# Will this change to a Trainium2 kernel pass its check?

The kernel runs 3 model parts in a row (pythia1b, helium, granmoe) on the 8 cores of one Trainium2 chip. It is written with Tile and Bass and kept as a source tree under src/, which a build step joins into one file. The check builds it, runs it in the instruction-level simulator with the race detector on, and compares the outputs with a reference. The source before the change passes.

## The change

~~~diff
--- a/src/helium/fold.py
+++ b/src/helium/fold.py
@@ -1,13 +1,17 @@
-from src.common import evacuate, fold
-from src.helium.config import ROWS
+from src.common.names import ALU
+from src.common.order import wait
 from src.pythia1b.config import LATE
-def tile(k, s, j):
-    p = k.he
-    bank = k.banks.next(s)
-    res = k.py.own[LATE][j]
-    done = fold.parts(k, bank, bank.f[:, 0:ROWS], [p.recv[:, r, j, :] for r in range(8)])
-    there = evacuate.add_tensor(k, bank, done, p.own[j][:], bank.f[:, 0:ROWS], res[:])
-    s.frees(done, p.recv)
-    s.frees(there, p.own[j], res)
+def tiles(k, s):
+    nc, p = k.nc, k.he
+    add = lambda out, a, b, after=None: k.dve.up(nc.vector.tensor_tensor(out=out, in0=a, in1=b, op=ALU.add), after=after)
+    m = add(p.total[:], p.recv[:, 0], p.recv[:, 1])
+    for r in range(2, 8):
+        m = add(p.total[:], p.total[:], p.recv[:, r], m)
+    s.frees(m, p.recv)
+    wait(nc.vector, m)
+    for j in range(2):
+        res = k.py.own[LATE][j]
+        there = add(p.own[j][:], p.total[:, j], res[:])
+        s.frees(there, p.own[j], res, p.total)
     return there
 
--- a/src/helium/gate.py
+++ b/src/helium/gate.py
@@ -22,17 +22,15 @@
     k.mark["g", f % 2] = there
     s.frees(there, p.hid[f], g, u, p.root)
     s.frees(b, g)
-def emit(k, s, gains, squares, which):
+def products(k, s, f, gains=None):
     p = k.he
+    bank = k.banks.next(s)
+    half(k, s, bank, p.w_gate, f, 0, gains)
+    up = half(k, s, bank, p.w_up, f, ROWS)
+    s.frees(up, p.w_gate[f // 4], p.w_up[f // 4], *p.h)
+    return bank, up
+def tiles(k, s, which, root):
     for f in which:
-        bank = k.banks.next(s)
-        half(k, s, bank, p.w_gate, f, 0, gains if f == 0 else None)
-        if f == 0:
-            next(squares), next(squares)
-        up = half(k, s, bank, p.w_up, f, ROWS)
-        if f == 0:
-            next(squares), next(squares)
-            k.mark["root"] = next(squares)
-        finish(k, s, bank, f, up, k.mark["root"])
-    s.frees(up, p.w_gate[f // 4], p.w_up[f // 4], *p.h)
+        bank, up = products(k, s, f)
+        finish(k, s, bank, f, up, root)
 
--- a/src/helium/norm.py
+++ b/src/helium/norm.py
@@ -1,5 +1,5 @@
 from src.common import rms
-from src.common.names import ACT
+from src.common.names import ACT, ALU, AX
 from src.common.order import wait
 from src.helium.config import EPS, K, ROWS
 def gains(k, s):
@@ -11,17 +11,26 @@
     return marks
 def squares(k, s):
     nc, p = k.nc, k.he
-    bank = k.banks.next(s)
-    read = [None, None]
+    read, total = [None, None], None
     for c in range(4):
         j, r = divmod(4 * c, 8)
         wait(nc.scalar, read[c % 2])
         there = k.act.up(nc.scalar.activation(out=p.sq[c % 2][:], in_=k.py.y[j][:, r:r + 4, :], func=ACT.Square))
         s.frees(there, k.py.y[j])
-        if c == 0:
-            wait(nc.tensor, bank.free)
-        read[c % 2] = rms.add_squares(k, bank.f[:, 0:ROWS], [p.sq[c % 2][:, i, :] for i in range(4)], c == 0, c == 3, there)
-        yield None
-    s.frees(read[1], *p.sq)
-    yield rms.inverse_root(k, bank, read[1], bank.f[:, 0:ROWS], p.root[:], 128 * K, k.use(k.eps)[:, 0:1], ACT.Silu)
+        wait(nc.vector, there, total)
+        part = p.acc[:, min(c, 1), :]
+        read[c % 2] = k.dve.up(nc.vector.tensor_reduce(out=part, in_=p.sq[c % 2][:].rearrange("p r t -> p t r"), axis=AX.X, op=ALU.add))
+        if c:
+            out = p.acc[:, 0, :] if c < 3 else p.sums[:]
+            total = k.dve.up(nc.vector.tensor_tensor(out=out, in0=p.acc[:, 0, :], in1=part, op=ALU.add), after=read[c % 2])
+    s.frees(total, *p.sq, p.acc)
+    return total
+def root(k, s, total):
+    p = k.he
+    bank = k.banks.next(s)
+    done = rms.add_squares(k, bank.f[:, 0:ROWS], [p.sums[:]], True, True, bank.free, total)
+    s.frees(done, p.sums)
+    there = rms.inverse_root(k, bank, done, bank.f[:, 0:ROWS], p.root[:], 128 * K, k.use(k.eps)[:, 0:1], ACT.Silu)
+    s.frees(there, p.root)
+    return there
 
--- a/src/helium/plan.py
+++ b/src/helium/plan.py
@@ -11,6 +11,9 @@
         self.u = [a("early", 57856 + 768 * i, f"u{i}", [P, ROWS], F32, (8, 8)) for i in range(2)]
         self.root = a("early", 59392, "root", [P, ROWS], F32, (8, 8))
         self.sq = [a("hm", 9216 + 1536 * i, f"sq{i}", [P, 4, ROWS], BF, (8, 8)) for i in range(2)]
+        self.acc = a("small", 9472, "h_acc", [P, 2, ROWS], F32, (8, 8))
+        self.sums = a("small", 11008, "h_sums", [P, ROWS], BF, (8, 8))
+        self.total = a("early", 11264, "h_total", [P, 2, ROWS], F32, (10, 10))
         self.h = [a("part", 6144 + 3072 * j, f"h{j}", [P, 8, ROWS], BF, (8, 8)) for j in range(2)]
         self.hid = [a("hid", 384 * f, f"h_hid{f}", [P, ROWS], BF, (8, 9)) for f in range(len(FF))]
         self.part = a("part", 6144, "h_part", [P, 16, ROWS], BF, (9, 10))
--- a/src/schedule.py
+++ b/src/schedule.py
@@ -87,9 +87,14 @@
 def helium(k):
     with Section(k) as s:
         gains = helium_norm.gains(k, s)
-        gate.emit(k, s, gains, helium_norm.squares(k, s), range(4))
+        total = helium_norm.squares(k, s)
+        first = [gate.products(k, s, f, None if f else gains) for f in range(3)]
+        root = helium_norm.root(k, s, total)
+        for f, (bank, up) in enumerate(first):
+            gate.finish(k, s, bank, f, up, root)
+        gate.tiles(k, s, (3,), root)
     with Section(k) as s:
-        gate.emit(k, s, None, None, range(4, 7))
+        gate.tiles(k, s, (4, 5, 6), root)
         keys.pad(k, s)
         k.stream.run(s, helium_load.down(k))
         k.stream.run(s, granmoe_load.output(k))
@@ -115,12 +120,11 @@
     with Section(k) as s:
         keys.pairs(k, s, range(12))
         down.tiles(k, s, EARLY, ODD[:2])
-        marks = [helium_fold.tile(k, s, j) for j in range(2)]
-        down.tiles(k, s, EARLY, ODD[2:3])
-        rows.turn(k, s, he.own, he.rows, (0, 1), *marks)
+        there = helium_fold.tiles(k, s)
+        down.tiles(k, s, EARLY, ODD[2:5])
+        rows.turn(k, s, he.own, he.rows, (0, 1), there)
     rows.send(k, he.rows, he.rows)
     with Section(k) as s:
-        down.tiles(k, s, EARLY, ODD[3:5])
         h, squared = granmoe_norm.rows(k, s)
         down.tiles(k, s, EARLY, ODD[5:6])
         root = granmoe_norm.root(k, s, squared)
~~~

## Review

The diff adds three tiles, h_acc, h_sums and h_total, in src/helium/plan.py with hand-given offsets and stages. Which areas, offsets and stage pairs do the neighbouring Helium tiles in that file occupy, and what other lines there bear on these three?

~~~text
$ cat -n src/helium/plan.py | sed -n '1,45p'
1	from src.common.names import BF, F32, P
2	from src.helium.config import FF, K, PARTS, ROWS
3	class Plan:
4	    def __init__(self, k):
5	        a = k.arena.place
6	        self.w_gate = [a("early", at, f"w_gate{i}", [P, K, PARTS[i][1]], BF, (3, 8)) for i, at in enumerate((0, 32768))]
7	        self.w_up = [a("early", at, f"h_w_up{i}", [P, K, PARTS[i][1]], BF, (3, 8)) for i, at in enumerate((16384, 44544))]
8	        self.w_down = [a("mlp", 8192 * (1 + i), f"h_w_down{i}", [P, 2, 2048], BF, (8, 9)) for i in range(3)]
9	        self.w_down.append(a("mlp", 32768, "h_w_down3", [P, 1, 2048], BF, (8, 9)))
10	        self.g = [a("early", 56320 + 768 * i, f"g{i}", [P, ROWS], F32, (8, 8)) for i in range(2)]
11	        self.u = [a("early", 57856 + 768 * i, f"u{i}", [P, ROWS], F32, (8, 8)) for i in range(2)]
12	        self.root = a("early", 59392, "root", [P, ROWS], F32, (8, 8))
13	        self.sq = [a("hm", 9216 + 1536 * i, f"sq{i}", [P, 4, ROWS], BF, (8, 8)) for i in range(2)]
14	        self.h = [a("part", 6144 + 3072 * j, f"h{j}", [P, 8, ROWS], BF, (8, 8)) for j in range(2)]
15	        self.hid = [a("hid", 384 * f, f"h_hid{f}", [P, ROWS], BF, (8, 9)) for f in range(len(FF))]
16	        self.part = a("part", 6144, "h_part", [P, 16, ROWS], BF, (9, 10))
17	        self.recv = a("late", 0, "h_recv", [P, 8, 2, ROWS], BF, (9, 11))
18	        self.last = a("small", 11520, "last_part", [P, 8, 24], BF, (9, 10))
19	        self.last_recv = a("small", 0, "last_recv", [P, 8, 8, 24], BF, (0, 10))
20	        self.own = [a("small", 7680 + 384 * j, f"h_own{j}", [P, ROWS], BF, (10, 11)) for j in range(2)]
21	        self.rows = a("early", 40960, "h_rows", [96, 2, 8, 256], BF, (10, 11))
~~~

h_total shares early with root and g, and h_acc and h_sums share small with h_own and last_part; the plan lines give stage pairs but not the other owners. Following the areas named in the diff, which tiles over the whole of src/ are placed in early or small, at which offsets and for which stages?

~~~text
$ grep -rnE '"(early|small)"' src
src/common/arena.py:6:    "small": 12288,
src/common/arena.py:8:    "early": 61440,
src/pythia1b/plan.py:6:        self.w_k = a("early", 0, "w_k", [P, K, 256], BF, (0, 2))
src/pythia1b/plan.py:7:        self.w_q = a("early", 8192, "w_q", [P, K, 256], BF, (0, 2))
src/pythia1b/plan.py:8:        self.w_v = a("early", 16384, "w_v", [P, K, 256], BF, (0, 2))
src/pythia1b/plan.py:9:        self.x = [a("early", 24576 + 4096 * i, f"x{i}", [P, 2048], BF, (0, 1)) for i in range(3)]
src/pythia1b/plan.py:10:        self.xt = a("early", 36864, "xt", [P, K, ROWS], BF, (1, 2))
src/pythia1b/plan.py:11:        self.ha = a("early", 49152, "ha", [P, K, ROWS], BF, (1, 2))
src/pythia1b/plan.py:35:        self.recv[0] = [a(*at, f"recv0{j}", [P, 8, HALF], BF, life) for j, (at, life) in enumerate(((("att", 2304), (7, 11)), (("early", 8192), (10, 11))))]
src/pythia1b/plan.py:37:        self.own = [[a("small", 6144 + 768 * (1 - h) + 384 * j, f"own{h}{j}", [P, HALF], BF, (5, 11)) for j in range(2)] for h in range(2)]
src/pythia1b/plan.py:38:        self.rows = [a("early", 49152, "rows0", [Q, 2, 8, 256], BF, (10, 11)), a("small", 8448, "rows1", [Q, 2, 1, 256], BF, (6, 11))]
src/granmoe/plan.py:15:        self.kt = a("early", 0, "g_kt", [P, PAIRS, KEYS], BF, (9, 10))
src/granmoe/plan.py:16:        self.y1 = a("early", 14336, "g_y1", [P, K, ROWS], BF, (10, 11))
src/granmoe/plan.py:17:        self.sq = a("early", 14720, "g_sq", [P, K, ROWS], BF, (10, 10))
src/granmoe/plan.py:18:        self.h = a("early", 15104, "g_h", [P, K, ROWS], BF, (10, 10))
src/granmoe/plan.py:19:        self.root = a("early", 15488, "g_root", [P, ROWS], F32, (10, 10))
src/granmoe/plan.py:20:        self.qkv = a("early", 15584, "g_qkv", [P, 2, ROWS], BF, (10, 10))
src/granmoe/plan.py:21:        self.qb = a("early", 15680, "g_qb", [P, PAIRS * 52], BF, (10, 10))
src/granmoe/plan.py:22:        self.vn = a("early", 16928, "g_vn", [ROWS, 64], BF, (10, 10))
src/granmoe/plan.py:23:        self.p = a("early", 17056, "g_p", [48, KEYS], BF, (10, 10))
src/granmoe/plan.py:24:        self.pt = a("early", 17728, "g_pt", [P, 3, 48], BF, (10, 10))
src/granmoe/plan.py:25:        self.mix = a("early", 18016, "g_mix", [P, 2, ROWS], BF, (10, 10))
src/granmoe/plan.py:26:        self.y2 = a("early", 18112, "g_y2", [P, K, ROWS], BF, (11, 11))
src/granmoe/plan.py:27:        self.rows = a("early", 18496, "g_rows", [ROWS, 1024], BF, (11, 11))
src/granmoe/plan.py:28:        self.soft = a("early", 20544, "g_soft", [48, 4], F32, (10, 10))
src/granmoe/plan.py:29:        self.recv = a("small", 3072, "g_recv", [P, 8, 192], BF, (0, 11))
src/helium/plan.py:6:        self.w_gate = [a("early", at, f"w_gate{i}", [P, K, PARTS[i][1]], BF, (3, 8)) for i, at in enumerate((0, 32768))]
src/helium/plan.py:7:        self.w_up = [a("early", at, f"h_w_up{i}", [P, K, PARTS[i][1]], BF, (3, 8)) for i, at in enumerate((16384, 44544))]
src/helium/plan.py:10:        self.g = [a("early", 56320 + 768 * i, f"g{i}", [P, ROWS], F32, (8, 8)) for i in range(2)]
src/helium/plan.py:11:        self.u = [a("early", 57856 + 768 * i, f"u{i}", [P, ROWS], F32, (8, 8)) for i in range(2)]
src/helium/plan.py:12:        self.root = a("early", 59392, "root", [P, ROWS], F32, (8, 8))
src/helium/plan.py:18:        self.last = a("small", 11520, "last_part", [P, 8, 24], BF, (9, 10))
src/helium/plan.py:19:        self.last_recv = a("small", 0, "last_recv", [P, 8, 8, 24], BF, (0, 10))
src/helium/plan.py:20:        self.own = [a("small", 7680 + 384 * j, f"h_own{j}", [P, ROWS], BF, (10, 11)) for j in range(2)]
src/helium/plan.py:21:        self.rows = a("early", 40960, "h_rows", [96, 2, 8, 256], BF, (10, 11))
~~~

The list shows early neighbours recv01 from 8192 and g_y1 from 14336 around h_total at 11264, and rows1 from 8448 and last_part from 11520 around h_acc and h_sums; widths remain open. Following a.place from the plan, does src/common/arena.py refuse overlaps, and how does it treat successive owners of the same bytes?

~~~text
$ cat -n src/common/arena.py | sed -n '1,70p'
1	from concourse import mybir
2	from src.common.names import BF, F32
3	REGIONS = {
4	    "const": 2816,
5	    "late": 12288,
6	    "small": 12288,
7	    "mlp": 73728,
8	    "early": 61440,
9	    "hm": 12288,
10	    "att": 14592,
11	    "hid": 6144,
12	    "part": 12288,
13	    "tail": 4864,
14	}
15	class Arena:
16	    def __init__(self, nc):
17	        self.nc = nc
18	        self.base, at = (nc.sbuf_base + 31) // 32 * 32, 0
19	        self.guard = nc.sbuf_tensor("arena", [128, sum(REGIONS.values())], mybir.dt.uint8)
20	        self.guard.__enter__()
21	        self.start = {}
22	        for name, size in REGIONS.items():
23	            self.start[name] = at
24	            at += size
25	        self.placed = []
26	    def close(self):
27	        self.guard.__exit__(None, None, None)
28	    def place(self, region, at, name, shape, dtype, phases):
29	        size = {BF: 2, F32: 4}[dtype]
30	        for n in shape[1:]:
31	            size *= n
32	        assert at % 32 == 0 and at + size <= REGIONS[region], (name, at, size, REGIONS[region])
33	        lo = self.start[region] + at
34	        for other, a, b, life in self.placed:
35	            if lo < b and a < lo + size:
36	                assert phases[0] > life[1] or life[0] > phases[1], f"{name} {phases} meets {other} {life}"
37	        self.placed.append((name, lo, lo + size, phases))
38	        return self.nc.alloc_sbuf_tensor_at(name, shape, dtype, offset=self.base + lo)
~~~

Arena.place refuses overlapping bytes whose stage spans meet, at lines 33 to 36. Hazards to settle: lost waits on sq, acc, sums and total; the bank holding for three products; root, g, u and hid reuse; the down order. Following wait, imported by the diff, what do wait and frees in src/common/order.py enforce?

~~~text
$ cat -n src/common/order.py | sed -n '1,75p'
1	class Count:
2	    def __init__(self, tc, name):
3	        self.name, self.sem = name, tc.alloc_semaphore(name)
4	        self.n = 0
5	        self.entry = 0
6	        self.seen = {}
7	    def up(self, inst, after=None, by=1):
8	        if after is not None and after[1] > after[0].entry:
9	            inst.wait_op(after[0].sem, after[1] - after[0].entry, "sem-ge")
10	        inst.then_inc(self.sem, by)
11	        self.n += by
12	        return self, self.n
13	def wait(engine, *marks):
14	    for mark in marks:
15	        if mark is None:
16	            continue
17	        count, value = mark
18	        if value > count.entry and value > count.seen.get(engine, 0):
19	            engine.wait_ge(count.sem, value - count.entry)
20	            count.seen[engine] = value
21	class Section:
22	    def __init__(self, k):
23	        self.k, self.done, self.last, self.constants = k, {}, {}, {}
24	    def __enter__(self):
25	        for count in self.k.counts:
26	            count.entry = count.n
27	            count.seen = {}
28	        self.guard = self.k.tc.tile_critical(done=self.done)
29	        self.guard.__enter__()
30	        self.banks = {}
31	        self.k.section = self
32	        return self
33	    def frees(self, mark, *tensors):
34	        count, value = mark
35	        assert value > count.entry, "a mark from before this section"
36	        for t in tensors:
37	            before = self.last.get((t.name, count.name))
38	            self.last[t.name, count.name] = (count, max(value, before[1] if before else 0), t)
39	    def __exit__(self, *exc):
40	        if exc[0] is None:
41	            for bank in self.banks.values():
42	                if bank.free is not None and bank.free[1] > bank.free[0].entry:
43	                    self.frees(bank.free, bank.tensor)
44	            for count, value, t in self.last.values():
45	                self.done.setdefault((count.sem, value - count.entry), []).append(t[:])
46	            for count in self.k.counts:
47	                if count.n > count.entry:
48	                    self.done.setdefault((count.sem, count.n - count.entry), [])
49	            if self.done:
50	                self.done[next(iter(self.done))].extend(t[:] for t in self.constants.values())
51	            self.k.section = None
52	        return self.guard.__exit__(*exc)
~~~

order.py showed that wait and up skip marks at or below the section entry, and that frees only records marks for the section exit; in-section order is by hand. Following the diff's products and finish, what do half and finish in src/helium/gate.py wait for, and when is each bank's free mark set?

~~~text
$ cat -n src/helium/gate.py | sed -n '1,40p'
1	from src.common.names import ACT, ALU, P
2	from src.common.order import wait
3	from src.helium.config import FF, K, ROWS
4	def half(k, s, bank, w, f, at, marks=None):
5	    nc, p, n = k.nc, k.he, FF[f]
6	    wait(nc.tensor, bank.free)
7	    order = [2 * r + j for j in range(2) for r in range(8)]
8	    for i, c in enumerate(order):
9	        wait(nc.tensor, marks and marks[i])
10	        inst = nc.tensor.matmul(bank.f[0:n, at:at + ROWS], lhsT=w[f // 4][:, c, f % 4 * P:f % 4 * P + n], rhs=p.h[c % 2][:, c // 2, :], start=i == 0, stop=i == K - 1)
11	    return k.pe.up(inst)
12	def finish(k, s, bank, f, up, root):
13	    nc, p, n = k.nc, k.he, FF[f]
14	    g, u = p.g[f % 2], p.u[f % 2]
15	    wait(nc.vector, up, root, k.mark.get(("g", f % 2)))
16	    a = k.dve.up(nc.vector.tensor_tensor(out=g[0:n], in0=bank.f[0:n, 0:ROWS], in1=p.root[0:n], op=ALU.mult))
17	    wait(nc.scalar, a)
18	    b = k.act.up(nc.scalar.activation(out=g[0:n], in_=g[0:n], func=ACT.Silu))
19	    bank.free = k.dve.up(nc.vector.tensor_tensor(out=u[0:n], in0=bank.f[0:n, ROWS:2 * ROWS], in1=p.root[0:n], op=ALU.mult))
20	    wait(nc.vector, b, bank.free)
21	    there = k.dve.up(nc.vector.tensor_tensor(out=p.hid[f][0:n], in0=g[0:n], in1=u[0:n], op=ALU.mult))
22	    k.mark["g", f % 2] = there
23	    s.frees(there, p.hid[f], g, u, p.root)
24	    s.frees(b, g)
25	def emit(k, s, gains, squares, which):
26	    p = k.he
27	    for f in which:
28	        bank = k.banks.next(s)
29	        half(k, s, bank, p.w_gate, f, 0, gains if f == 0 else None)
30	        if f == 0:
31	            next(squares), next(squares)
32	        up = half(k, s, bank, p.w_up, f, ROWS)
33	        if f == 0:
34	            next(squares), next(squares)
35	            k.mark["root"] = next(squares)
36	        finish(k, s, bank, f, up, k.mark["root"])
37	    s.frees(up, p.w_gate[f // 4], p.w_up[f // 4], *p.h)
~~~

Three products now hold banks before the first finish, and root takes one more. Following k.banks.next from the diff, where is the bank pool defined and built, and where are bank.free and the he marks used over src/?

~~~text
$ grep -rnE 'class Bank|Banks\(|banks\.next|\.free\b|mark\[|def turn|def add_squares|def inverse_root' src
src/schedule.py:62:        s.frees(k.mark["scores"], p.q, p.k)
src/schedule.py:80:        wait(k.nc.sync, k.mark["hid", EARLY, 4])
src/common/evacuate.py:6:        bank.free = k.act.up(engine.copy(out=out, in_=in_))
src/common/evacuate.py:8:        bank.free = k.dve.up(engine.tensor_copy(out=out, in_=in_))
src/common/evacuate.py:9:    return bank.free
src/common/evacuate.py:13:        bank.free = k.act.up(engine.activation(out=out, in_=in_, func=ACT.Identity, bias=column, scale=1.0))
src/common/evacuate.py:15:        bank.free = k.dve.up(engine.tensor_scalar_add(out, in_, column))
src/common/evacuate.py:16:    return bank.free
src/common/evacuate.py:24:    bank.free = k.dve.up(inst)
src/common/evacuate.py:25:    return bank.free
src/common/evacuate.py:28:    bank.free = k.dve.up(k.nc.vector.tensor_scalar(out=out, in0=in_, scalar1=column, scalar2=factor, op0=ALU.add, op1=ALU.mult))
src/common/evacuate.py:29:    return bank.free
src/common/transpose.py:4:    wait(nc.tensor, bank.free, *marks)
src/common/warm.py:4:    bank = k.banks.next(s)
src/common/warm.py:6:    wait(k.nc.tensor, bank.free)
src/common/warm.py:9:    bank.free = k.pe.up(inst)
src/common/banks.py:2:class Bank:
src/common/banks.py:7:        self.free = None
src/common/banks.py:8:class Banks:
src/common/order.py:42:                if bank.free is not None and bank.free[1] > bank.free[0].entry:
src/common/order.py:43:                    self.frees(bank.free, bank.tensor)
src/common/rows.py:4:def turn(k, s, own, rows, which, *marks):
src/common/rows.py:6:    bank = k.banks.next(s)
src/common/rms.py:3:def add_squares(k, out, squares, first, last, *marks):
src/common/rms.py:9:def inverse_root(k, bank, done, sums, out, features, eps, then):
src/common/rms.py:12:    bank.free = k.act.up(nc.scalar.activation(out=out, in_=sums, func=ACT.Sqrt, bias=eps, scale=1.0 / features))
src/common/rms.py:14:    wait(nc.vector, bank.free)
src/common/vectors.py:23:    def turn(self, s):
src/common/vectors.py:25:        bank = k.banks.next(s)
src/common/matmul.py:4:    wait(nc.tensor, bank.free, *marks)
src/common/softmax.py:12:    bank.free = k.act.up(nc.scalar.activation(out=out, in_=scores, func=ACT.Exp, bias=stat[:, 0:1], scale=scale, accum_out=stat[:, 1:2]))
src/common/softmax.py:13:    wait(nc.vector, bank.free)
src/common/kernel.py:10:        self.banks = Banks(tc.nc)
src/pythia1b/down.py:6:    bank = k.banks.next(s)
src/pythia1b/down.py:14:    k.mark["down"] = there
src/pythia1b/mix.py:5:def turn(k, s, half):
src/pythia1b/mix.py:7:    bank = k.banks.next(s)
src/pythia1b/mix.py:13:    done = transpose.into(k, bank, pairs, Q, k.mark["p", 2 * half], k.mark["p", 2 * half + 1])
src/pythia1b/mix.py:22:    k.mark["pt", half] = there
src/pythia1b/mix.py:26:        bank = k.banks.next(s)
(115 lines in all)
~~~

gate.py sets bank.free at line 19 only within finish, so a bank taken by products keeps its old mark until then; the search for the bank pool gave src/common/banks.py and src/common/kernel.py line 10 but not the number of banks. Following those, what does Banks do, line by line?

~~~text
$ grep -rnE '^' src/common/banks.py
1:from src.common.names import BF, F32, P
2:class Bank:
3:    def __init__(self, nc, i):
4:        self.tensor = nc.alloc_psum_tensor(f"bank{i}", [P, 512], F32)
5:        self.f = self.tensor[:]
6:        self.b = self.tensor[:].bitcast(BF)
7:        self.free = None
8:class Banks:
9:    def __init__(self, nc):
10:        self.ring = [Bank(nc, i) for i in range(8)]
11:        self.turn = 0
12:    def next(self, section):
13:        bank = self.ring[self.turn % 8]
14:        self.turn += 1
15:        section.banks[bank.tensor.name] = bank
16:        return bank
17:    def plain(self):
18:        bank = self.ring[self.turn % 8]
19:        self.turn += 1
20:        return bank
~~~

The ring has eight banks, so the three products and root take four different ones before any repeats. Another hazard is the second half of the diff: five down tiles and fold now share one section, with rows.turn given one mark. Following the hunk of src/schedule.py, what precedes, shares and follows these sections?

~~~text
$ cat -n src/schedule.py | sed -n '68,140p'
68	        k.x.scatter_parts(p.recv[LATE][j][:], p.part[LATE][j][:])
69	def late_exchange(k):
70	    p = k.py
71	    with Section(k) as s:
72	        up.tiles(k, s, EARLY, (0, 1, 2))
73	        fold.tile(k, s, LATE, 0)
74	    k.x.gather_tiles(p.y[0][:], p.own[LATE][0][:])
75	    with Section(k) as s:
76	        fold.tile(k, s, LATE, 1)
77	    k.x.gather_tiles(p.y[1][:], p.own[LATE][1][:])
78	    with Section(k) as s:
79	        up.tiles(k, s, EARLY, (3, 4))
80	        wait(k.nc.sync, k.mark["hid", EARLY, 4])
81	        k.stream.run(s, helium_load.gate_up(k, 1))
82	        up.tiles(k, s, EARLY, (5, 6, 7))
83	        rows.turn(k, s, p.own[LATE], p.rows[LATE], (0, 1))
84	    with Section(k) as s:
85	        down.tiles(k, s, EARLY, EVEN[:1])
86	        k.nc.scalar.preload_act_table(ACT.Sqrt)
87	def helium(k):
88	    with Section(k) as s:
89	        gains = helium_norm.gains(k, s)
90	        gate.emit(k, s, gains, helium_norm.squares(k, s), range(4))
91	    with Section(k) as s:
92	        gate.emit(k, s, None, None, range(4, 7))
93	        keys.pad(k, s)
94	        k.stream.run(s, helium_load.down(k))
95	        k.stream.run(s, granmoe_load.output(k))
96	        k.stream.run(s, granmoe_load.cache(k, "k"))
97	        k.stream.run(s, granmoe_load.projections(k))
98	        k.stream.run(s, granmoe_load.cache(k, "v"))
99	    with Section(k) as s:
100	        down.tiles(k, s, EARLY, EVEN[1:2])
101	        helium_down.tiles(k, s, range(8))
102	    k.x.send(k.he.last_recv[:], k.he.last[:], repeat="R p d t -> S p R d t")
103	    with Section(k) as s:
104	        helium_down.tiles(k, s, range(8, 16))
105	        output.zeros(k, s)
106	    k.x.send(k.he.recv[:], k.he.part[:], rearrange="R p (S a) t -> S p R a t")
107	def granmoe(k):
108	    p, he = k.py, k.he
109	    rows.send(k, p.late_rows, p.rows[LATE])
110	    with Section(k) as s:
111	        down.tiles(k, s, EARLY, EVEN[2:])
112	    k.x.scatter_parts(p.recv[EARLY][0][:], p.part[EARLY][0][:])
113	    out = k.outs[0]
114	    rows.store(k, [ENG.SP], [(k.nc.sync, p.rows[LATE][:], out[192:384, 0:256]), (k.nc.sync, p.late_rows[:, :, 1:8], out[192:384, 256:])])
115	    with Section(k) as s:
116	        keys.pairs(k, s, range(12))
117	        down.tiles(k, s, EARLY, ODD[:2])
118	        marks = [helium_fold.tile(k, s, j) for j in range(2)]
119	        down.tiles(k, s, EARLY, ODD[2:3])
120	        rows.turn(k, s, he.own, he.rows, (0, 1), *marks)
121	    rows.send(k, he.rows, he.rows)
122	    with Section(k) as s:
123	        down.tiles(k, s, EARLY, ODD[3:5])
124	        h, squared = granmoe_norm.rows(k, s)
125	        down.tiles(k, s, EARLY, ODD[5:6])
126	        root = granmoe_norm.root(k, s, squared)
127	        there = granmoe_project.emit(k, s, h, root)
128	        down.tiles(k, s, EARLY, ODD[6:7])
129	        new, marks = granmoe_project.turn(k, s, there)
130	        down.tiles(k, s, EARLY, ODD[7:8])
131	        wait(k.nc.tensor, *marks)
132	    k.x.scatter_parts(p.recv[EARLY][1][:], p.part[EARLY][1][:])
133	    with Section(k) as s:
134	        there = granmoe_scores.emit(k, s)
135	        fold.tile(k, s, EARLY, 0)
136	        warm.fill(k, s, 12)
137	        there = granmoe_mix.turn(k, s, there)
138	        warm.fill(k, s, 5)
139	        there = granmoe_mix.values(k, s, there, new)
140	        warm.fill(k, s, 5)
~~~

schedule.py showed kt pairs and two calls of down.tiles ahead of rows.turn, and the next section now starting with granmoe_norm.rows. Following add_squares and inverse_root, found in src/common/rms.py, does the sum accept one bf16 tile, and which waits guard bank, sums and root?

~~~text
$ cat -n src/common/rms.py | sed -n '1,30p'
1	from src.common.names import ACT
2	from src.common.order import wait
3	def add_squares(k, out, squares, first, last, *marks):
4	    nc = k.nc
5	    wait(nc.tensor, *marks)
6	    for i, sq in enumerate(squares):
7	        inst = nc.tensor.matmul(out, lhsT=k.use(k.ones)[:], rhs=sq, start=first and i == 0, stop=last and i == len(squares) - 1)
8	    return k.pe.up(inst)
9	def inverse_root(k, bank, done, sums, out, features, eps, then):
10	    nc = k.nc
11	    wait(nc.scalar, done)
12	    bank.free = k.act.up(nc.scalar.activation(out=out, in_=sums, func=ACT.Sqrt, bias=eps, scale=1.0 / features))
13	    nc.scalar.preload_act_table(then)
14	    wait(nc.vector, bank.free)
15	    return k.dve.up(nc.vector.reciprocal(out=out, in_=out))
~~~

rms.py loops over any number of squares and waits for the marks it is given; root waits done on Scalar and its reciprocal waits on Vector, so one sums tile is accepted. Following rows.turn, found in src/common/rows.py at line 4, does it index its marks per tile, and what does one mark cover?

~~~text
$ cat -n src/common/rows.py | sed -n '1,40p'
1	from src.common import evacuate, transpose
2	from src.common.names import P
3	Q = 96
4	def turn(k, s, own, rows, which, *marks):
5	    nc, n = k.nc, len(which)
6	    bank = k.banks.next(s)
7	    pairs = [(bank.b[0:Q, P * (n * t + i):P * (n * t + i + 1)], own[j][:, Q * t:Q * (t + 1)]) for t in range(2) for i, j in enumerate(which)]
8	    done = transpose.into(k, bank, pairs, P, *marks)
9	    out = rows[:, :, 0, P * which[0]:P * (which[-1] + 1)]
10	    there = evacuate.copy(k, nc.vector, bank, done, out, bank.b[0:Q, 0:2 * P * n].rearrange("p (t f) -> p t f", t=2))
11	    s.frees(done, *(own[j] for j in which))
12	    s.frees(there, rows)
13	def send(k, dst, src):
14	    k.x.send_home(dst[:, :, :, :], lambda r: [(dst[:, t, r], src[:, t, 0]) for t in range(2)])
15	def store(k, engines, stores):
16	    for _ in k.x.at_home(*engines):
17	        for queue, rows, out in stores:
18	            queue.dma_start(out=out.rearrange("(t p) n -> p t n", p=Q), in_=rows.rearrange("p t r f -> p t (r f)"))
~~~

rows.turn hands every mark to transpose.into, whose line 4 waits for them on Tensor, so one later Vector mark covers both h_own tiles. The diff drops k.mark root, emit and tile and imports AX. Do any other lines in src/ still use these, which widths hold (ROWS, HALF, KEYS), and is AX defined?

~~~text
$ grep -rnE 'mark(\[|\.get\()"?(root|down|g)"|gate\.emit|helium_fold|\bAX\b|^(ROWS|HALF|KEYS|PAIRS|K|Q|ODD|EVEN|FF|PARTS)\b|^(ROWS|HALF).*=|\.tensor_reduce|self\.(pe|dve|act|pool|counts)\b|^ALU|self\.mark' src
src/schedule.py:9:from src.helium import down as helium_down, fold as helium_fold, gate, load as helium_load, norm as helium_norm
src/schedule.py:14:EVEN, ODD = range(0, 16, 2), range(1, 16, 2)
src/schedule.py:90:        gate.emit(k, s, gains, helium_norm.squares(k, s), range(4))
src/schedule.py:92:        gate.emit(k, s, None, None, range(4, 7))
src/schedule.py:118:        marks = [helium_fold.tile(k, s, j) for j in range(2)]
src/common/names.py:5:ALU = mybir.AluOpType
src/common/names.py:6:AX = mybir.AxisListType
src/common/rows.py:3:Q = 96
src/common/softmax.py:1:from src.common.names import ACT, AX
src/common/softmax.py:7:        m = k.dve.up(nc.vector.reduce_max(out=stat[:, 0:1], in_=scores, axis=AX.X, negate=True))
src/common/softmax.py:9:        m = k.dve.up(nc.vector.reduce_max(out=stat[:, 3:4], in_=scores, axis=AX.X))
src/common/kernel.py:11:        self.pe, self.act, self.dve, self.pool = (Count(tc, n) for n in ("pe", "act", "dve", "pool"))
src/common/kernel.py:14:        self.counts = [self.pe, self.act, self.dve, self.pool, *self.small, *self.stream.lanes]
src/common/kernel.py:15:        self.mark = {}
src/pythia1b/down.py:14:    k.mark["down"] = there
src/pythia1b/config.py:1:ROWS, K = 384, 16
src/pythia1b/config.py:2:HALF = 192
src/pythia1b/config.py:4:Q = 96
src/granmoe/config.py:1:ROWS, K = 24, 8
src/granmoe/config.py:2:PAIRS = 12
src/granmoe/config.py:3:KEYS = 321
src/helium/config.py:1:ROWS, K = 192, 16
src/helium/config.py:2:FF = [128] * 6 + [112]
src/helium/config.py:3:PARTS = [(0, 512), (512, 368)]
src/helium/gate.py:22:    k.mark["g", f % 2] = there
src/helium/gate.py:35:            k.mark["root"] = next(squares)
src/helium/gate.py:36:        finish(k, s, bank, f, up, k.mark["root"])
~~~

The search found AX in names.py line 6, no other caller of emit, tile or the root mark, and widths 192, 12 and 321; it found no existing tensor_reduce line, so that API stays unread. Following src/pythia1b/down.py from the earlier result, what do the down tiles moved ahead of rows.turn wait for, write and free?

~~~text
$ cat -n src/pythia1b/down.py | sed -n '1,30p'
1	from src.common import evacuate, matmul
2	from src.common.names import P
3	from src.pythia1b.config import FF_TILES, HALF, HEAD_TILES
4	def tile(k, s, half, d):
5	    nc, p = k.nc, k.py
6	    bank = k.banks.next(s)
7	    cols = slice(d * P, (d + 1) * P)
8	    pairs = [(p.w_o[:, m, cols], p.mix[half][:, m, :]) for m in range(HEAD_TILES)]
9	    pairs += [(p.w_down[f // 2][:, f % 2, cols], p.hid[half][f][:]) for f in range(FF_TILES)]
10	    done = matmul.group(k, bank, bank.f[:, 0:HALF], pairs)
11	    engine = nc.scalar if d // 2 % 2 else nc.vector
12	    there = evacuate.copy(k, engine, bank, done, p.part[half][d % 2][:, d // 2, :], bank.f[:, 0:HALF])
13	    s.frees(there, p.part[half][d % 2])
14	    k.mark["down"] = there
15	    return done
16	def tiles(k, s, half, which):
17	    p = k.py
18	    for d in which:
19	        done = tile(k, s, half, d)
20	    s.frees(done, p.w_o, *p.w_down, p.mix[half], *p.hid[half])
~~~

down.py showed that each down tile takes its own bank, evacuates into part, frees part by its own mark, and keeps no order with fold, so the move reorders independent work. Open by reading: the tensor_reduce interface, evacuate.copy's and matmul.group's full bodies, helium_norm.gains, granmoe_norm.rows. Does the check of the changed kernel pass, or does one of these open points decide it?

## Verdict

1. Change: Vector sums the squares and Tensor finishes from one h_sums tile; three products precede the first finish; fold adds on Vector into h_total; ODD[3:5] moves before rows.turn.
2. Memory: h_acc is 9472 to 11008 (2*192*4 bytes), after rows1 (8448 + 2*256*2 = 9472). h_sums ends at 11008 + 192*2 = 11392, below last_part at 11520. h_total is 11264 to 12800, between recv01's end (8192 + 8*192*2 = 11264) and g_y1 at 14336; g_kt ends at 12*321*2 = 7704; w_gate0 ends at stage 8. Arena lines 33-36 accept these.
3. Squares: Scalar waits for the reduce two steps back before rewriting sq; Vector waits for there and the previous total before rewriting acc; each total waits for its reduce. rms.py lines 5, 11 and 14 order sums, bank and root.
4. Banks: the ring has eight; products and root hold four different ones; finish sets free on the three banks of the products, and inverse_root (rms.py line 12) on root's.
5. Root: finish waits for it in section one; in section two order.py line 18 skips the mark, as it did before, and frees on p.root hands it to Tile.
6. Fold: each add into h_total after the first waits for the one before, then Vector waits for m ahead of the two h_own adds; rows.turn waits for the last mark, which likely covers both h_own tiles on one in-order count.
7. Down tiles share no tile with fold. Open: tensor_reduce's interface, gains and granmoe_norm.rows, unread; rounding of h_sums to bf16 is likely small. Weightiest is the reduce chain, and it holds: passes.

Forecast: passes.

## The check

~~~text
tile_stack_pythia1b_helium_granmoe.py: 49 modules, 1346 lines
Relative error of output 0 in the simulator: 4.121e-03
Relative error of output 1 in the simulator: 4.896e-03
Relative error of output 2 in the simulator: 4.998e-03
1 passed
~~~

## What the pass rests on

The check passed, with relative errors near 4 to 5e-03, so none of the open points decided it. One new handoff is h_sums, written by Vector in squares and read by Tensor in root. Does any other wait on Tensor in src/helium/norm.py, through gains or root, cover that handoff if the total mark were gone?

~~~text
$ cat -n src/helium/norm.py | sed -n '1,40p'
1	from src.common import rms
2	from src.common.names import ACT, ALU, AX
3	from src.common.order import wait
4	from src.helium.config import EPS, K, ROWS
5	def gains(k, s):
6	    nc, p, marks = k.nc, k.he, []
7	    for j in range(2):
8	        for r in range(8):
9	            marks.append(k.dve.up(nc.vector.tensor_scalar_mul(p.h[j][:, r, :], k.py.y[j][:, r, :], k.col("helium_g_m", 2 * r + j))))
10	        s.frees(marks[-1], k.py.y[j])
11	    return marks
12	def squares(k, s):
13	    nc, p = k.nc, k.he
14	    read, total = [None, None], None
15	    for c in range(4):
16	        j, r = divmod(4 * c, 8)
17	        wait(nc.scalar, read[c % 2])
18	        there = k.act.up(nc.scalar.activation(out=p.sq[c % 2][:], in_=k.py.y[j][:, r:r + 4, :], func=ACT.Square))
19	        s.frees(there, k.py.y[j])
20	        wait(nc.vector, there, total)
21	        part = p.acc[:, min(c, 1), :]
22	        read[c % 2] = k.dve.up(nc.vector.tensor_reduce(out=part, in_=p.sq[c % 2][:].rearrange("p r t -> p t r"), axis=AX.X, op=ALU.add))
23	        if c:
24	            out = p.acc[:, 0, :] if c < 3 else p.sums[:]
25	            total = k.dve.up(nc.vector.tensor_tensor(out=out, in0=p.acc[:, 0, :], in1=part, op=ALU.add), after=read[c % 2])
26	    s.frees(total, *p.sq, p.acc)
27	    return total
28	def root(k, s, total):
29	    p = k.he
30	    bank = k.banks.next(s)
31	    done = rms.add_squares(k, bank.f[:, 0:ROWS], [p.sums[:]], True, True, bank.free, total)
32	    s.frees(done, p.sums)
33	    there = rms.inverse_root(k, bank, done, bank.f[:, 0:ROWS], p.root[:], 128 * K, k.use(k.eps)[:, 0:1], ACT.Silu)
34	    s.frees(there, p.root)
35	    return there
~~~

The lines of norm.py show that gains gives Tensor its first sixteen Vector marks of the section, and that seven more Vector counts follow up to the final total, so no wait there covers h_sums without it. Does the race detector, named RaceCondition, judge by semaphore order or by when accesses overlap in time?

~~~text
$ grep -rnE 'RaceCondition|[Rr]ace detector|happens.before|vector.clock' lib/concourse
(library or docs, not printed)
~~~

The search pointed to the stub lib/concourse/race_detector.pyi, where RaceCondition is defined at line 41. Does that stub say that an access must be proved ordered by semaphores, or just that two accesses must not overlap in time, for an SBUF write by Vector and a read by Tensor?

~~~text
$ cat -n lib/concourse/race_detector.pyi | sed -n '1,75p'
(library or docs, not printed)
~~~

Lines 1 to 75 of the stub state no rule for an SBUF write by Vector and a read by Tensor. The edit drops the total mark from line 31 of src/helium/norm.py. Does the check then report a RaceCondition on h_sums, an uninitialized read, or a pass?

The total mark given to add_squares at line 31 of src/helium/norm.py makes Tensor wait until Vector has written h_sums at line 25. The waits on gains reach just the first sixteen Vector counts of the section, seven short of the final total. Without the mark, nothing read so far orders the matmul in root after that write. The race detector should raise RaceCondition on h_sums; if Tensor is early in simulated time, the bytes would be uninitialized or another tensor's instead.

~~~diff
--- a/src/helium/norm.py
+++ b/src/helium/norm.py
@@ -28,7 +28,7 @@
 def root(k, s, total):
     p = k.he
     bank = k.banks.next(s)
-    done = rms.add_squares(k, bank.f[:, 0:ROWS], [p.sums[:]], True, True, bank.free, total)
+    done = rms.add_squares(k, bank.f[:, 0:ROWS], [p.sums[:]], True, True, bank.free)
     s.frees(done, p.sums)
     there = rms.inverse_root(k, bank, done, bank.f[:, 0:ROWS], p.root[:], 128 * K, k.use(k.eps)[:, 0:1], ACT.Silu)
     s.frees(there, p.root)
~~~

The build should succeed and the run should fail with a RaceCondition between the Vector write of h_sums and the Tensor read of it at src/common/rms.py line 7; an uninitialized read is the less likely outcome.

~~~text
tile_stack_pythia1b_helium_granmoe.py: 49 modules, 1346 lines
E   concourse.bass_interp.WorkerRaceCondition: Worker process crashed during simulation: 1 (exit code 1), 2 (exit code 1), 3 (exit code 1), 4 (exit code 1), 5 (exit code 1), 6 (exit code 1), 7 (exit code 1), 8 (exit code 1)
E   Worker 1 raised bass_rust.RaceCondition: Single-core race (core 0)
E   READ(timed_kernel/h_sums_191) without proper synchronization with prior op WRITE(timed_kernel/h_sums_191) which is DVE instruction #130, but this READ is only synchronized with DVE instructions through #123.
E   Prior Instruction I-1572 : DVE TensorTensor wait:S[dve]>=121 out=[dt.bfloat16@timed_kernel/h_sums_191_set:[[192, 128], [1, 192]]] in=[dt.float32@timed_kernel/h_acc_190_set:[[384, 128], [1, 192]], dt.float32@timed_kernel/h_acc_190_set+192:[[384, 128], [1, 192]]] op=AluOpType.add  update:S[dve]++1 layer=timed_kernel
E   Current Instruction I-1685 :  PE Matmult out=[dt.float32@bank1_set:[[512, 128], [1, 192]]] in=[dt.bfloat16@timed_kernel/h_sums_191_set:[[192, 128], [1, 192]], dt.bfloat16@timed_kernel/ones_95_set:[[128, 128], [1, 128]]] start_tensor_calc=True stop_tensor_calc=True tile_size=(128, 128) tile_position=(0, 0)  update:S[pe]++1 layer=timed_kernel
E   Prior WRITE AP: PhysicalAccessPattern(ap=[[192, 128], [1, 192]], offset=0, dtype=dt.bfloat16, dynamic_ap_info=None, memref='timed_kernel/h_sums_191', memsetref='timed_kernel/h_sums_191_set', shape_register=None, bass_ap=None)
E   Current READ AP: PhysicalAccessPattern(ap=[[192, 128], [1, 192]], offset=0, dtype=dt.bfloat16, dynamic_ap_info=None, memref='timed_kernel/h_sums_191', memsetref='timed_kernel/h_sums_191_set', shape_register=None, bass_ap=None)
E   Shadow view of prior WRITE:1135
E   Shadow view of current READ:1135
E   Prior Instruction Traceback:
E     File "test_sim_stack_pythia1b_helium_granmoe.py", line 1161, in test_tile_stack_pythia1b_helium_granmoe
E       _rtest()
E     File "test_sim_stack_pythia1b_helium_granmoe.py", line 867, in test_tile_stack_pythia1b_helium_granmoe
E       _ret = tile_stack_pythia1b_helium_granmoe_kernel(tc, ins, outs)
E     File "src/main.py:15, in tile_stack_pythia1b_helium_granmoe_kernel
E       schedule__run(tc, ins, outs)
E     File "src/schedule.py:26, in schedule__run
E       schedule__helium(k)
E     File "src/schedule.py:90, in schedule__helium
E       total = helium_norm__squares(k, s)
E     File "src/helium/norm.py:25, in helium_norm__squares
E       total = k.dve.up(nc.vector.tensor_tensor(out=out, in0=p.acc[:, 0, :], in1=part, op=common_names__ALU.add), after=read[c % 2])
E   Current Instruction Traceback:
E     File "test_sim_stack_pythia1b_helium_granmoe.py", line 1161, in test_tile_stack_pythia1b_helium_granmoe
E       _rtest()
E     File "test_sim_stack_pythia1b_helium_granmoe.py", line 867, in test_tile_stack_pythia1b_helium_granmoe
E       _ret = tile_stack_pythia1b_helium_granmoe_kernel(tc, ins, outs)
E     File "src/main.py:15, in tile_stack_pythia1b_helium_granmoe_kernel
E       schedule__run(tc, ins, outs)
E     File "src/schedule.py:26, in schedule__run
E       schedule__helium(k)
E     File "src/schedule.py:92, in schedule__helium
E       root = helium_norm__root(k, s, total)
E     File "src/helium/norm.py:31, in helium_norm__root
E       done = common_rms__add_squares(k, bank.f[:, 0:helium_config__ROWS], [p.sums[:]], True, True, bank.free)
E     File "src/common/rms.py:7, in common_rms__add_squares
E       inst = nc.tensor.matmul(out, lhsT=k.use(k.ones)[:], rhs=sq, start=first and i == 0, stop=last and i == len(squares) - 1)
E   caused by RuntimeError: in instruction I-1685: OpDebugInfo(OpDebugInfoData { op_name: None, tensorizer_id: None, filename: Some("tile_stack_pythia1b_helium_granmoe.py"), lineno: Some(575), bass_funcname: Some("common_rms__add_squares"), kernel_name: Some("test_tile_stack_pythia1b_helium_granmoe:timed_kernel"), 
E   (The other workers' errors are in this exception's `raised`, and on stderr.)
1 failed
~~~

## Why

In src/helium/norm.py, Vector writes h_sums at line 25 and root passes that instruction's mark, total, to add_squares, whose line 5 in src/common/rms.py makes Tensor wait on the dve semaphore before the matmul at line 7. The changed kernel passed; with total dropped from line 31, worker 1 raised RaceCondition: the write was DVE instruction #130, while Tensor's read was synchronized through #123. The runs isolate this wait alone; the other waits, the arena offsets and the eight-bank ring were not tested separately. In these runs and in the earlier source, Helium's sum of squares passed where Tensor waited for the mark of the engine that wrote its input, and the one version whose Tensor waits stopped at an earlier count of that engine failed.

Read before the verdict: src/helium/plan.py:1-45, src/common/arena.py:1-70, src/common/order.py:1-75, src/helium/gate.py:1-40, src/schedule.py:68-140, src/common/rms.py:1-30, src/common/rows.py:1-40, src/pythia1b/down.py:1-30.
